# Will this change to a Trainium2 kernel pass its check?

The kernel runs 4 model parts in a row (lintf, samvit, mingru, tinystar) on the 8 cores of one Trainium2 chip. It is written with Tile and Bass and kept as a source tree under src/, which a build step joins into one file. The check builds it, runs it in the instruction-level simulator with the race detector on, and compares the outputs with a reference. The source before the change passes.

## The change

~~~diff
--- a/src/common/consts.py
+++ b/src/common/consts.py
@@ -8,6 +8,7 @@
     ("const", "eps6", [P, 1], F32),
     ("const", "flag_state", [P, 1], F32),
     ("const", "beacon", [P, 32], BF),
+    ("const", "beacon_src", [P, 2], BF),
     ("const", "flag_hidden", [P, 1], F32),
     ("const", "flag_sums", [P, 1], F32),
     ("const", "flag_z", [P, 1], F32),
--- a/src/common/rank0.py
+++ b/src/common/rank0.py
@@ -17,10 +17,12 @@
     k.cc.remote_dma(dst, src, remote_sem=k.cc_sem[name], pid=to.peer_pid, routing_id=to.peer_routing_id, dma_engine_mask=to.peer_dma_mask)
 def beacon(k):
     i = k.beacons = getattr(k, "beacons", 0) + 1
+    if i == 1:
+        k.pool.memset(k.t["beacon_src"][:, :], 1.0)
     for arm in k.tc.SwitchCoreId([POOL], n=128):
         rank = arm.logical % CORES
         if rank:
-            transfer(k, f"b{rank}", k.t["beacon"][rank : rank + 1, 2 * i : 2 * i + 2], k.t["ones"][0:1, 0:2], peer(arm))
+            transfer(k, f"b{rank}", k.t["beacon"][rank : rank + 1, 2 * i : 2 * i + 2], k.t["beacon_src"][0:1, 0:2], peer(arm))
 def beacons(k):
     for arm in k.tc.SwitchCoreId([POOL, SP], n=128):
         if arm.logical % CORES == 0:
--- a/src/schedule.py
+++ b/src/schedule.py
@@ -39,7 +39,12 @@
         groups = [*lin_loads.loads(ins), *sam_loads.loads(ins), *min_loads.loads(ins), *tin_loads.loads(ins)]
         groups[16:16] = [tin_loads.past(ins, "k"), tin_loads.past(ins, "v")]
         take = Stream(k, groups, ORDER).take
+        rank0.beacon(k)
         setup.first(k, take)
+        k.pool.keepalive_nop([k.pool.lower_ap(k.t["lin_x"][:, 0:64])])
+        rank0.beacon(k)
+        k.pool.keepalive_nop([k.pool.lower_ap(k.slot_of["lin_wk"][:, 0:64])])
+        rank0.beacon(k)
         lintf(k, take)
         samvit(k, take)
         mingru(k, take)
@@ -49,6 +54,7 @@
         s.raises(k.t["flag_state"], s.act, s.dve)
         state.run(k, s, norm_in.run(k, s, norm_in.stats(k, s)))
     exchange.all_gather(k, "state", k.t["lin_parts"][:], k.t["lin_part"][:].rearrange(FLAT), "R p c -> S p R c")
+    rank0.beacon(k)
     take(12, "flag_state", pause=1.5)
     with section(k, "lin_q") as s:
         query.run(k, s)
@@ -56,9 +62,6 @@
         sam_bias.prepare(k, s)
     vectors.load(k, "samvit", k.pool)
     vectors.load(k, "mingru", k.pool)
-    for name in ("lin_up1", "lin_down1", "sam_wv"):
-        k.pool.keepalive_nop([k.pool.lower_ap(k.slot_of[name][:, 0:64])])
-        rank0.beacon(k)
     setup.zeros(k)
     with section(k, "cols_lintf") as s:
         vectors.columns(k, s, "lintf", 2)
@@ -96,7 +99,6 @@
     with section(k, "sam_k") as s:
         project_in.keys(k, s)
     exchange.pair_swap(k, "k", [(k.t["sam_k"][:, 1], k.t["sam_k"][:, 0])])
-    rank0.beacon(k)
     with section(k, "sam_v") as s:
         project_in.values(k, s)
     exchange.pair_swap(k, "v", [(k.t["sam_v"][64:128, :], k.t["sam_v"][0:64, :])])
~~~

## Review

The change moves beacon calls in src/schedule.py and gives them a new source tile beacon_src. Open: which calls of beacon and beacons exist in src, and where the beacon, ones and cc_sem objects are defined?

~~~text
$ grep -rnE 'beacon|cc_sem|"ones"' src
src/tinystar/queries.py:9:    s.holds(k.t["min_y"], k.t["tin_h"], *(k.t["tin_a_" + n] for n in ("sq", "c", "t", "rstd")), k.t["ones"], k.t[EPS], k.t["cols_tinystar"])
src/tinystar/attention.py:15:            mms.append((out[:, :, i * 72 : i * 72 + 72], k.t["ones"][0:72, :], row))
src/tinystar/attention.py:54:    sums = lambda out: [[(out, k.t["ones"][:], p[:, j, :], [ready[j]]) for j in range(7)]]
src/tinystar/attention.py:68:    s.holds(vn, rinv, mix, tmp, p, k.t["ones"], k.t["swap"], k.slot_of["tin_k"], *(k.banks[b] for b in (plan.MIX, plan.ACROSS)))
src/tinystar/second.py:15:    s.holds(*(k.t[n] for n in ("ident", "ones", EPS, "vec_tinystar", "cols_tinystar")))
src/samvit/project_in.py:9:    s.holds(y, h, *(k.t["sam_a_" + n] for n in ("sq", "c", "t", "rstd")), k.t["ones"], k.t[EPS], k.t["cols_samvit"])
src/samvit/attention.py:30:    sums = lambda out: [[(out[a : a + 64], k.t["ones"][:, a : a + 64], pt[:, :, a : a + 64])] for a in (0, 64)]
src/samvit/attention.py:35:    s.holds(*(k.t["sam_" + n] for n in ("q", "k", "v", "pb", "mx", "p", "pt", "rinv")), k.t["ident"], k.t["ones"])
src/samvit/second.py:15:    s.holds(*(k.t[n] for n in ("ident", "ones", EPS, "vec_samvit", "cols_samvit")))
src/schedule.py:61:        rank0.beacon(k)
src/schedule.py:99:    rank0.beacon(k)
src/schedule.py:190:    rank0.beacons(k)
src/common/mm.py:23:    ones, out = k.t["ones"], k.banks[b]
src/common/norm.py:23:        m = mm.chain(s.pe, ((tot, k.t["ones"][:], xb[:, kt, :]) for kt in kts), after=[after[1]])
src/common/norm.py:30:    m = mm.chain(s.pe, ((var, k.t["ones"][:], sq[:, kt, :]) for kt in kts), after=[m], last=[sq])
src/common/rank0.py:17:    k.cc.remote_dma(dst, src, remote_sem=k.cc_sem[name], pid=to.peer_pid, routing_id=to.peer_routing_id, dma_engine_mask=to.peer_dma_mask)
src/common/rank0.py:18:def beacon(k):
src/common/rank0.py:19:    i = k.beacons = getattr(k, "beacons", 0) + 1
src/common/rank0.py:23:            transfer(k, f"b{rank}", k.t["beacon"][rank : rank + 1, 2 * i : 2 * i + 2], k.t["ones"][0:1, 0:2], peer(arm))
src/common/rank0.py:24:def beacons(k):
src/common/rank0.py:29:                k.cc.wait_inc(k.cc_sem[f"b{r}"], n * k.beacons, acquire=[k.t["beacon"][r : r + 1, :]])
src/common/rank0.py:49:            k.cc.wait_inc(k.cc_sem[name], increments(len(pieces)), acquire=[gather[:, :]])
src/common/rank0.py:58:            k.cc.wait_inc(k.cc_sem[name], increments(1), acquire=[rows[n : CORES * n, :]])
src/common/consts.py:5:    ("const", "ones", [P, P], BF),
src/common/consts.py:10:    ("const", "beacon", [P, 32], BF),
src/common/consts.py:16:    ident, swap, ones, ones_bd = (k.t[n] for n in ("ident", "swap", "ones", "ones_bd"))
src/common/exchange.py:19:    "b0": ("beacon",),
src/common/exchange.py:26:        k.cc, k.cc_sem = cc, dict(zip(names, cc.sems))
src/common/exchange.py:29:    inc = k.cc.remote_dma_broadcast_einops(dst, src, remote_sem=k.cc_sem[name], repeat=pattern)
src/common/exchange.py:30:    k.cc.wait_inc(k.cc_sem[name], inc, acquire=[dst])
src/common/exchange.py:32:    inc = k.cc.remote_dma_broadcast_einops(dst, src, remote_sem=k.cc_sem[name], rearrange=pattern)
src/common/exchange.py:33:    k.cc.wait_inc(k.cc_sem[name], inc, acquire=[dst])
src/common/exchange.py:35:    sem = k.cc_sem[name]
src/mingru/stats.py:16:    m = mm.chain(s.pe, ((var, k.t["ones"][:], sq[:, kt, :]) for kt in range(KT)), after=[m])
src/mingru/stats.py:19:    s.holds(k.t["sam_y"], sq, rs, sh, k.t["ones"], k.t[EPS])
src/mingru/second.py:15:    s.holds(*(k.t[n] for n in ("ident", "ones", EPS, "vec_mingru", "cols_mingru")))
src/lintf/second.py:19:    s.holds(x2, x2b, *(k.t["lin_" + n] for n in ("sq", "c", "t", "rstd", "hn")), k.t["ones"], k.t[EPS], k.t["cols_lintf"])
~~~

The lines show that beacons calls wait_inc with n times k.beacons and acquire on the beacon row; the schedule was not shown. This look is to find out the order of calls around the moved beacons in src/schedule.py.

~~~text
$ cat -n src/schedule.py | sed -n '1,75p'
1	from contextlib import ExitStack
2	from src import outputs, setup
3	from src.common import arena, consts, exchange, rank0, rows, tables, vectors
4	from src.common.kit import Kit
5	from src.common.ring import Ring
6	from src.common.section import section
7	from src.common.stream import Stream
8	from src.lintf import loads as lin_loads
9	from src.lintf import mix, norm_in, query, state
10	from src.lintf import plan as lin_plan
11	from src.lintf import second as lin_second
12	from src.mingru import gates, own, stats
13	from src.mingru import loads as min_loads
14	from src.mingru import plan as min_plan
15	from src.mingru import second as min_second
16	from src.samvit import attention as sam_attention
17	from src.samvit import bias as sam_bias
18	from src.samvit import loads as sam_loads
19	from src.samvit import plan as sam_plan
20	from src.samvit import project_in
21	from src.samvit import second as sam_second
22	from src.tinystar import attention as tin_attention
23	from src.tinystar import keys as tin_keys
24	from src.tinystar import loads as tin_loads
25	from src.tinystar import plan as tin_plan
26	from src.tinystar import queries
27	from src.tinystar import second as tin_second
28	SLOTS = 16
29	FLAT = "p a b -> p (a b)"
30	ORDER = [*range(16), 0, 6, 7, 8, 9, 10, 11, 12, 13, 1, 2]
31	PLANS = (consts.PLAN, vectors.PLAN, lin_plan.TENSORS, sam_plan.TENSORS, min_plan.TENSORS, tin_plan.TENSORS)
32	def run(tc, ins, outs):
33	    with ExitStack() as es:
34	        k = Kit(tc, ins, outs)
35	        es.enter_context(arena.placed(k, PLANS, SLOTS, min_plan.APART))
36	        k.gathers = outputs.gathers(k)
37	        es.enter_context(exchange.opened(k, k.gathers))
38	        es.enter_context(tc.manual_schedule())
39	        groups = [*lin_loads.loads(ins), *sam_loads.loads(ins), *min_loads.loads(ins), *tin_loads.loads(ins)]
40	        groups[16:16] = [tin_loads.past(ins, "k"), tin_loads.past(ins, "v")]
41	        take = Stream(k, groups, ORDER).take
42	        setup.first(k, take)
43	        lintf(k, take)
44	        samvit(k, take)
45	        mingru(k, take)
46	        tinystar(k, take)
47	def lintf(k, take):
48	    with section(k, "lin_in") as s:
49	        s.raises(k.t["flag_state"], s.act, s.dve)
50	        state.run(k, s, norm_in.run(k, s, norm_in.stats(k, s)))
51	    exchange.all_gather(k, "state", k.t["lin_parts"][:], k.t["lin_part"][:].rearrange(FLAT), "R p c -> S p R c")
52	    take(12, "flag_state", pause=1.5)
53	    with section(k, "lin_q") as s:
54	        query.run(k, s)
55	    with section(k, "sam_bias_in") as s:
56	        sam_bias.prepare(k, s)
57	    vectors.load(k, "samvit", k.pool)
58	    vectors.load(k, "mingru", k.pool)
59	    for name in ("lin_up1", "lin_down1", "sam_wv"):
60	        k.pool.keepalive_nop([k.pool.lower_ap(k.slot_of[name][:, 0:64])])
61	        rank0.beacon(k)
62	    setup.zeros(k)
63	    with section(k, "cols_lintf") as s:
64	        vectors.columns(k, s, "lintf", 2)
65	    k.filler = sam_bias.filler(k)
66	    with section(k, "lin_attend1") as s:
67	        x2 = lin_second.output(k, s, 1, mix.mixed(k, s, 1, mix.state(k, s)))
68	        ready = lin_second.normed(k, s, 1, *x2)
69	        tables.use(k, "gelu")
70	        ring = Ring(*lin_plan.REST[1]["ring"])
71	        sam_bias.collect(k, s, ring)
72	        lin_second.down(k, s, ring, 1, x2[0], lin_second.up(k, s, ring, ready))
73	    tables.use(k, "ln_exp")
74	    with section(k, "cols_samvit") as s:
75	        vectors.columns(k, s, "samvit", 3)
~~~

Calls of beacon stand at lines 61 (three rounds) and 99, and beacons at 190, so four rounds before and four after. Hazards open: unwritten ones or beacon_src, a beacon ahead of setup or exchange, order on Pool. What does src/setup.py write in first?

~~~text
$ cat -n src/setup.py | sed -n '1,60p'
1	from concourse.bass import ds
2	from src.common import consts, mm, tables, vectors
3	from src.common.section import section
4	from src.samvit import bias as sam_bias
5	from src.tinystar import keys as tin_keys
6	def first(k, take):
7	    for name in vectors.ROWS:
8	        k.dve.memset(k.t[f"vec_{name}"][:], 0.0)
9	    vectors.load(k, "first", k.act)
10	    pid = k.sp.partition_id()
11	    for half in range(2):
12	        rows = k.ins["lintf_x"][ds(pid * 64 + half * 512, 64), :]
13	        k.sp.dma_start(out=k.t["lin_x"][half * 64 : half * 64 + 64, :], in_=rows)
14	    k.act.nop(cycle_cnt=1000)
15	    take(1, queues=(k.sp, k.act))
16	    take(1)
17	    tables.use(k, "ln_exp")
18	    vectors.load(k, "lintf", k.sp)
19	    sam_bias.load(k, k.sp)
20	    with section(k, "consts") as s:
21	        mm.idle(k, s, 18, 0, [consts.make(k, s)])
22	        s.holds(k.banks[0])
23	    k.dve.memset(k.t["lin_v"][:, :, 128:129], 1.0)
24	    k.dve.memset(k.t["lin_sbd"][:], 0.0)
25	    k.pid = k.pool.partition_id()
26	    k.pool.memset(k.t["sam_q"][:], 0.0)
27	def zeros(k):
28	    with section(k, "masks") as s:
29	        tin_keys.masks(k, s)
~~~

The grep showed that src/common/consts.py holds the ones and beacon entries at lines 5 and 10. The question here: who writes ones, and on which engine, and is beacon written at all?

~~~text
$ cat -n src/common/consts.py | sed -n '1,60p'
1	from src.common.kit import BF, F32, OP, P
2	PLAN = [
3	    ("const", "ident", [P, P], BF),
4	    ("const", "swap", [P, P], BF),
5	    ("const", "ones", [P, P], BF),
6	    ("const", "ones_bd", [P, P], BF),
7	    ("const", "eps5", [P, 1], F32),
8	    ("const", "eps6", [P, 1], F32),
9	    ("const", "flag_state", [P, 1], F32),
10	    ("const", "beacon", [P, 32], BF),
11	    ("const", "flag_hidden", [P, 1], F32),
12	    ("const", "flag_sums", [P, 1], F32),
13	    ("const", "flag_z", [P, 1], F32),
14	]
15	def make(k, s):
16	    ident, swap, ones, ones_bd = (k.t[n] for n in ("ident", "swap", "ones", "ones_bd"))
17	    a = s.pool.memset(ident[:], 0.0)
18	    a = s.pool.affine_select(ident[:], ident[:], [[-1, P]], OP.not_equal, 1.0, base=0, channel_multiplier=1, after=[a])
19	    first = s.dve.memset(ones[:], 1.0)
20	    s.dve.memset(k.t["eps5"][:], 1e-5)
21	    s.dve.memset(k.t["eps6"][:], 1e-6)
22	    b = s.dve.memset(ones_bd[:], 0.0)
23	    for c in (0, 64):
24	        s.dve.memset(ones_bd[c : c + 64, c : c + 64], 1.0, after=[b])
25	    s.dve.tensor_copy(swap[:, 0:64], ident[:, 64:128], after=[a])
26	    s.dve.tensor_copy(swap[:, 64:128], ident[:, 0:64])
27	    s.holds(ident, swap, ones, ones_bd, k.t["eps5"], k.t["eps6"])
28	    return first
~~~

The lines show setup.first filling lin_x through two SP DMAs, writing ones on DVE inside consts.make, and no beacon memset. The question: where does the library define remote_dma and wait_inc?

~~~text
$ grep -rnE 'def (collective|remote_dma|wait_inc|keepalive_nop|lower_ap|SwitchCoreId|remote_dma_broadcast_einops)\b' lib/concourse
(library or docs, not printed)
~~~

The grep pointed to remote_dma at line 1108 of tile.py. The question: what does remote_dma wait on locally?

~~~text
$ cat -n lib/concourse/tile.py | sed -n '1106,1185p'
(library or docs, not printed)
~~~

The grep pointed to wait_inc at line 727 of tile.py. The question: what does wait_inc do with repeated increments on one semaphore?

~~~text
$ cat -n lib/concourse/tile.py | sed -n '690,769p'
(library or docs, not printed)
~~~

remote_dma passes remote_sem_alloc_barrier_wait from _entry_barrier_wait_once, and the first send now lies in SwitchCoreId arms with rank above 0 rather than in all_gather at schedule.py line 51. The question: where does the library define that wait and its per-path bookkeeping?

~~~text
$ grep -rnE '_entry_barrier_wait_once|barrier_waited|barrier_path|class _BarrierPath|_waited_on_every_path' lib/concourse/tile.py
(library or docs, not printed)
~~~

The grep pointed to tile.py lines 1404 to 1430 for the arms and the barrier wait. The question: does the barrier wait in arms leave rank 0 without one, and may later sends of rank 0 then go unwaited?

~~~text
$ cat -n lib/concourse/tile.py | sed -n '1390,1440p'
(library or docs, not printed)
~~~

The grep pointed to tile.py lines 2564 to 2574 where the end of a collective asserts on barrier_waited and some_cores_skipped. The question: does closing the collective refuse when the first wait lay in only some arms?

~~~text
$ cat -n lib/concourse/tile.py | sed -n '2545,2624p'
(library or docs, not printed)
~~~

Where some_cores_skipped is set, closing refuses only if barrier_path.waited is false as well. The grep pointed to line 505: what does _BarrierPath.waited return?

~~~text
$ cat -n lib/concourse/tile.py | sed -n '504,526p'
(library or docs, not printed)
~~~

waited is true once a wait stands outside arms, which all_gather at schedule.py line 51 gives. The question: what does a send wait for on the same core?

~~~text
$ cat -n lib/concourse/tile.py | sed -n '612,690p'
(library or docs, not printed)
~~~

Ring resets for rank 0, which sends nothing in beacon arms, stay open. Does the changed kernel pass the check?

## Verdict

1. The change sends three beacons around setup.first and one after all_gather, from the new beacon_src. The keepalive_nop reads move to lin_x and the lin_wk slot. schedule.py lines 61 and 99 gave four rounds; four remain, so beacons still announces n times 4 on b1 to b7, and columns 2 to 9 of 32 are used.
2. Source: ones is written on DVE in consts.make, after the first beacon. beacon_src is written by Pool before it; ordinary Tile tracking likely orders the send.
3. Entry barrier: the first send now lies in arms that rank 0 skips. _entry_barrier_wait_once attaches a wait per block, and all_gather adds one outside arms, so _BarrierPath.waited should be true and closing should not refuse.
4. Pool stalls: lin_x is loaded by SP in setup.first, ahead of its nop. No wait of that load on Pool was seen, so a cycle is unlikely.
5. The heaviest risk is the descriptor-ring reset for rank 0, still open; tile.py lines 657 to 664 likely place it ahead of the first send, with SwitchCoreId adding none. Likely it passes.

Forecast: passes.

## The check

~~~text
tile_stack_lintf_samvit_mingru_tinystar.py: 50 modules, 1591 lines
Relative error of output 0 in the simulator: 2.576e-03
Relative error of output 1 in the simulator: 3.557e-03
Relative error of output 2 in the simulator: 4.698e-03
Relative error of output 3 in the simulator: 5.228e-03
1 passed
~~~

## What the pass rests on

The changed kernel passed the check. The choice on which it rests most is likely the Pool memset of beacon_src ahead of the first send. The question: which library lines speak of a read of uninitialized memory, and does any concern a remote DMA source?

~~~text
$ grep -rnE '(?i)uninitiali[sz]ed' lib/concourse
(nothing)
~~~

The question here: does src/common/rank0.py now hold the memset of beacon_src ahead of the SwitchCoreId arms?

~~~text
$ cat -n src/common/rank0.py | sed -n '16,30p'
16	def transfer(k, name, dst, src, to):
17	    k.cc.remote_dma(dst, src, remote_sem=k.cc_sem[name], pid=to.peer_pid, routing_id=to.peer_routing_id, dma_engine_mask=to.peer_dma_mask)
18	def beacon(k):
19	    i = k.beacons = getattr(k, "beacons", 0) + 1
20	    if i == 1:
21	        k.pool.memset(k.t["beacon_src"][:, :], 1.0)
22	    for arm in k.tc.SwitchCoreId([POOL], n=128):
23	        rank = arm.logical % CORES
24	        if rank:
25	            transfer(k, f"b{rank}", k.t["beacon"][rank : rank + 1, 2 * i : 2 * i + 2], k.t["beacon_src"][0:1, 0:2], peer(arm))
26	def beacons(k):
27	    for arm in k.tc.SwitchCoreId([POOL, SP], n=128):
28	        if arm.logical % CORES == 0:
29	            for r in range(1, 8):
30	                n = peer_bits(r)
~~~

The grep with that pattern returned no line in lib/concourse; rank0.py lines 20 to 21 hold the memset ahead of the arms. The question: does the check stop the kernel when beacon_src is sent without being written?

The Pool memset of beacon_src at rank0.py lines 20 and 21 gives the early beacons a written source. The first send stands before setup.first, hence before consts.make writes ones, so this memset is the write that makes the move possible. Without it, ranks 1 to 7 send four bytes of beacon_src, a tile of its own in the const region, which nothing writes. The simulator should find the remote DMA reading SBUF bytes not last written through beacon_src and stop with a message of an uninitialized read on those workers.

~~~diff
--- a/src/common/rank0.py
+++ b/src/common/rank0.py
@@ -17,8 +17,6 @@
     k.cc.remote_dma(dst, src, remote_sem=k.cc_sem[name], pid=to.peer_pid, routing_id=to.peer_routing_id, dma_engine_mask=to.peer_dma_mask)
 def beacon(k):
     i = k.beacons = getattr(k, "beacons", 0) + 1
-    if i == 1:
-        k.pool.memset(k.t["beacon_src"][:, :], 1.0)
     for arm in k.tc.SwitchCoreId([POOL], n=128):
         rank = arm.logical % CORES
         if rank:
~~~

The build likely succeeds and the run likely fails as a bad read: an uninitialized read of beacon_src by the first remote DMA on one or more of workers 2 to 8, with no deadlock and no race.

~~~text
tile_stack_lintf_samvit_mingru_tinystar.py: 50 modules, 1589 lines
E   concourse.bass_interp.WorkerFailure: Worker process crashed during simulation: 2 (exit code 1), 5 (exit code 1), 6 (exit code 1), 7 (exit code 1)
E   Worker 2 raised RuntimeError: Attempt to read data for sbuf tensor timed_kernel/beacon_src_102 (id: 15) accessed memory that's uninitialized [len(self.mem_ids) = 167]
E   caused by RuntimeError: in instruction I-265: OpDebugInfo(OpDebugInfoData { op_name: None, tensorizer_id: None, filename: Some("tile_stack_lintf_samvit_mingru_tinystar.py"), lineno: Some(234), bass_funcname: Some("common_rank0__transfer"), kernel_name: Some("test_tile_stack_lintf_samvit_mingru_tinystar:timed_kernel"), 
E   (The other workers' errors are in this exception's `raised`, and on stderr.)
1 failed
~~~

## Why

In src/common/rank0.py the changed beacon sends from beacon_src, which a Pool memset writes when i == 1, ahead of the SwitchCoreId arms. The first beacon call now stands before setup.first in src/schedule.py, and so before consts.make writes ones, the old source. With the memset the kernel passed; with only the memset removed, worker 2, core 1, stopped on an uninitialized read of beacon_src in an instruction from transfer. That pair shows that the new source needs a write. The runs do not isolate what orders the memset before the send, nor the entry barrier, the moved keepalive_nop reads or an untried early send from ones. In these runs the beacon sends held where their source tile was written earlier in the program than the first beacon send, and failed where nothing wrote it.

Read before the verdict: src/schedule.py:1-75, src/setup.py:1-60, src/common/consts.py:1-60, lib/concourse/tile.py:1106-1185, lib/concourse/tile.py:690-769, lib/concourse/tile.py:1390-1440, lib/concourse/tile.py:2545-2624, lib/concourse/tile.py:504-526, lib/concourse/tile.py:612-690.
